# Will this change to a Trainium2 kernel pass its check?

The kernel runs 3 model parts in a row (gptneo, difft, gpt2xl) on the 8 cores of one Trainium2 chip. It is written with Tile and Bass and kept as a source tree under src/, which a build step joins into one file. The check builds it, runs it in the instruction-level simulator with the race detector on, and compares the outputs with a reference. The source before the change passes.

## The change

~~~diff
--- a/src/common/arena.py
+++ b/src/common/arena.py
@@ -22,16 +22,18 @@
         bisect.insort(placed, (at, at + size, born, dies))
         out[name] = at
     return out, max((p[1] for p in placed), default=0)
-def pack(rows, limit=0, tries=80):
+def pack(rows, limit=0, tries=400):
     rng = random.Random(1)
-    weight = {n: (d - b + 1) * size for n, (size, b, d) in rows.items()}
-    best = None
-    for i in range(tries):
-        names = sorted(rows, key=lambda n: (-weight[n] * (rng.uniform(0.3, 1.0) if i else 1.0), n))
-        got = place(rows, names)
-        best = got if best is None or got[1] < best[1] else best
+    names = sorted(rows, key=lambda n: (-(rows[n][2] - rows[n][1] + 1) * rows[n][0], n))
+    best = place(rows, names)
+    for _ in range(tries):
         if best[1] <= limit:
             break
+        got = place(rows, names)
+        best = got if got[1] < best[1] else best
+        top = max(names, key=lambda n: got[0][n] + rows[n][0])
+        at = names.index(top)
+        names.insert(rng.randrange(at) if at else 0, names.pop(at))
     return best
 def spans(order):
     first, last = {"start": -1, "end": len(order)}, {"start": -1, "end": len(order)}
--- a/src/common/ctx.py
+++ b/src/common/ctx.py
@@ -1,4 +1,5 @@
 from src.common.world import ACT, ALU
+LAST = {}
 class Ctx:
     def __init__(self, tc, ins, outs, arena):
         self.tc, self.nc, self.ins, self.outs, self.arena = tc, tc.nc, ins, outs, arena
@@ -21,5 +22,5 @@
         return nc.vector.tensor_scalar(out=out, in0=in_, scalar1=scale, scalar2=bias, op0=ALU.mult, op1=ALU.add)
 def chain(nc, out, pairs, first=True, last=True):
     for i, (lhsT, rhs) in enumerate(pairs):
-        nc.tensor.matmul(out, lhsT=lhsT, rhs=rhs, start=first and i == 0, stop=last and i == len(pairs) - 1)
+        LAST["pe"] = nc.tensor.matmul(out, lhsT=lhsT, rhs=rhs, start=first and i == 0, stop=last and i == len(pairs) - 1)
 
--- a/src/common/partial.py
+++ b/src/common/partial.py
@@ -10,7 +10,7 @@
     return out
 def shaped(ps, act):
     return ps if act.ndim == 2 else ps.rearrange("p (r o) -> p r o", r=act.shape[1])
-def run(k, chunk, w, acts, tiles, name, pieces, on="aav"):
+def run(k, chunk, w, acts, tiles, name, pieces, on="a"):
     nc, a = k.nc, k.arena
     n = chunk.tokens
     per = tiles // pieces
--- a/src/common/rows.py
+++ b/src/common/rows.py
@@ -15,5 +15,6 @@
     width = rows.shape[1]
     whole = nc.dram_tensor(f"{chunk.name}_whole", [chunk.tokens, width], BF16)
     rows_to_root(k, whole[:, :], rows, stream, chunk.blocks)
+    yield
     nc.sync.dma_start(out=out[chunk.span, :], in_=whole[:, :])
 
--- a/src/common/stream.py
+++ b/src/common/stream.py
@@ -1,3 +1,5 @@
+from concourse import mybir
+from src.common.ctx import LAST
 RING = 16
 DESCRIPTOR = 1024
 class Weight:
@@ -12,28 +14,35 @@
 class Ring:
     def __init__(self, tc, name, count=RING):
         self.tc, self.sems, self.turn = tc, [tc.alloc_semaphore(f"{name}{i}") for i in range(count)], 0
-    def send(self, tiles, transfers):
+    def send(self, tiles, transfers, cap=DESCRIPTOR, after=None):
         sem = self.sems[self.turn % len(self.sems)]
         self.turn += 1
-        with self.tc.tile_critical(done={(sem, 16 * len(transfers)): tiles}):
+        with self.tc.tile_critical(done={(sem, 16 * len(transfers)): tiles}) as section:
             for engine, out, src in transfers:
-                engine.dma_start(out=out, in_=src, max_dma_last_dim=DESCRIPTOR).then_inc(sem, 16)
+                engine.dma_start(out=out, in_=src, max_dma_last_dim=cap).then_inc(sem, 16)
+        if after is not None:
+            wait = mybir.DependencyInfo(mybir.DependencyClass.Sync, mybir.DependencyReason.DATA)
+            self.tc.add_manual_dep(section, after.ins.name, wait, reason="a load that starts no earlier, to leave the DMA engines to the exchanges")
 class Stream:
     def __init__(self, k):
         self.k, self.lists, self.ring, self.weights = k, {}, Ring(k.tc, "load"), {}
-    def add(self, name, *sources):
-        self.lists[name] = sources
+    def add(self, name, *sources, turned=False, cap=DESCRIPTOR):
+        self.lists[name] = sources, turned, cap
     def issue(self, name):
         nc, a = self.k.nc, self.k.arena
         tiles, at, each = [], 0, None
+        sources, turned, cap = self.lists.pop(name)
         while f"{name}.{len(tiles)}" in a.table:
             piece = f"{name}.{len(tiles)}"
             tile, (p, kt, _) = a.new(piece), a.table[piece][0]
             each = each or kt
             transfers, col = [], 0
-            for src in self.lists[name]:
+            for src in sources:
                 cols = slice(col, col + src.shape[1])
                 col = cols.stop
+                if turned:
+                    transfers.append((nc.sync, tile[:, :, cols], src.rearrange("(p k) c -> p k c", p=p)[:, at : at + kt, :]))
+                    continue
                 full = min(kt, src.shape[0] // p - at)
                 step = full if src.shape[1] * 2 <= DESCRIPTOR else 1
                 for i in range(0, full, step or 1):
@@ -42,9 +51,8 @@
                 if full < kt:
                     rest = src.shape[0] - (at + full) * p
                     transfers.append((nc.sync, tile[:rest, full, cols], src[(at + full) * p :, :]))
-            self.ring.send([tile], transfers)
+            self.ring.send([tile], transfers, cap, LAST.get("pe"))
             tiles.append(tile)
             at += kt
         self.weights[name] = Weight(tiles, each)
-        del self.lists[name]
 
--- a/src/common/vectors.py
+++ b/src/common/vectors.py
@@ -1,23 +1,22 @@
 from src.common.world import BF16, F32
-ROWS = 3
+ROWS = 2
 TILES = {f"vec_rows{i}": ([128, 128], BF16, "start", "vec.turn") for i in range(ROWS)} | {f"vec_cols{i}": ([128, 128], F32, "start", "end") for i in range(ROWS)}
 class Vectors:
     def __init__(self, k):
         self.k, self.at = k, {}
-    def load(self, ring, tile, sources):
+    def load(self, tile, sources):
         k = self.k
-        rows, r, transfers = k.arena.new(f"vec_rows{tile}"), 0, []
+        rows, r, dma = k.arena.new(f"vec_rows{tile}"), 0, k.nc.gpsimd.dma_start
         k.nc.gpsimd.memset(rows[:], 0.0)
         for name, src in sources.items():
             full, rest = divmod(src.shape[0], 128)
             n = full + (rest > 0)
             self.at[name] = (tile, r, n)
-            transfers.append((k.nc.scalar, rows[r : r + full, :], src[: full * 128].rearrange("(k p) -> k p", p=128)))
+            dma(out=rows[r : r + full, :], in_=src[: full * 128].rearrange("(k p) -> k p", p=128))
             if rest:
-                transfers.append((k.nc.scalar, rows[r + full : r + n, :rest], src[full * 128 :].rearrange("(p k) -> k p", k=1)))
+                dma(out=rows[r + full : r + n, :rest], in_=src[full * 128 :].rearrange("(p k) -> k p", k=1))
             r += n
         assert r <= 128
-        ring.send([rows], transfers)
     def turn(self, tile):
         k = self.k
         ps = k.arena.bank("tp", [128, 128], BF16)
--- a/src/difft/finish.py
+++ b/src/difft/finish.py
@@ -5,10 +5,9 @@
     n = chunk.name
     y = a.new(f"{n}_y")
     yield from total.add_parts(k, f"{n}2", KT, PIECES[letter], a.get(f"{n}_x1"), y)
-    yield
     r = a.new(f"{n}_rows")
     yield from rows.to_rows(k, y[:], r[:], KT)
     if after:
         after(r)
-    rows.to_output(k, chunk, r[:], k.outs[1], n)
+    yield from rows.to_output(k, chunk, r[:], k.outs[1], n)
 
--- a/src/difft/plan.py
+++ b/src/difft/plan.py
@@ -16,7 +16,7 @@
     "d_cos": ([128, 4, 48], BF16, "d.const", every("qkv")),
     "d_sin": ([128, 4, 48], BF16, "d.const", every("qkv")),
     "d_h": ([128, KT, 128], BF16, "dA.qkv", every("qkv"), 2),
-    "d_rope": ([128, 2, 384], F32, "dA.qkv", every("qkv"), 2),
+    "d_rope": ([128, 2, 384], F32, "dA.qkv", every("qkv")),
     "d_qk": ([128, 2 * PAIR, DQ], BF16, "dA.qkv", every("qkv"), 2),
     "d_qT": ([DQ, PAIR, 512], BF16, "dA.qkv", every("attn")),
     "d_kT": ([DQ, PAIR, 512], BF16, "dA.qkv", every("attn")),
--- a/src/difft/proj.py
+++ b/src/difft/proj.py
@@ -7,7 +7,7 @@
     n = chunk.name
     mixT = a.get(f"{n}_mixT")
     acts = [mixT[:, c].rearrange("p r j t -> p (r j t)") for c in range(PAIR)]
-    yield from partial.run(k, chunk, k.w["d_wo"], acts, KT, f"{n}1", PIECES[letter])
+    yield from partial.run(k, chunk, k.w["d_wo"], acts, KT, f"{n}1", PIECES[letter], "av")
 def mid(k, letter, y):
     a, chunk = k.arena, CHUNKS[letter]
     n = chunk.name
--- a/src/gpt2xl/cache.py
+++ b/src/gpt2xl/cache.py
@@ -1,15 +1,18 @@
+from src.common.ctx import LAST
 from src.common.world import BF16
 from src.gpt2xl.config import DH, HEADS, PAIRS, SEQS
 from src.gpt2xl.plan import P
 HALF = SEQS // 2
-def load_keys(k, half):
+def load_keys(k, ring, half):
     src = k.ins[P + "k_past"][half * HALF : (half + 1) * HALF].rearrange("b h s e -> s (b h) e")
-    k.nc.sync.dma_start(out=k.arena.new("x_k")[:], in_=src)
-def load_values(k):
-    t = k.arena.new("x_v")
+    t = k.arena.new("x_k")
+    ring.send([t], [(k.nc.sync, t[:], src)], after=LAST.get("pe"))
+def load_values(k, ring):
+    t, transfers = k.arena.new("x_v"), []
     for b in range(0, SEQS, HALF):
         src = k.ins[P + "v_past"][b : b + HALF].rearrange("b h s e -> s (b h) e")
-        k.nc.sync.dma_start(out=t[:, b * HEADS : (b + HALF) * HEADS, :], in_=src)
+        transfers.append((k.nc.sync, t[:, b * HEADS : (b + HALF) * HEADS, :], src))
+    ring.send([t], transfers, after=LAST.get("pe"))
 def heads_of(j, b):
     at = b * HEADS + 2 * j
     return slice(at, at + (2 if j < PAIRS - 1 else 1))
@@ -17,7 +20,7 @@
     for j in range(PAIRS):
         for b in range(SEQS):
             yield j * SEQS + b, heads_of(j, b)
-def transpose_keys(k):
+def transpose_keys(k, ring):
     nc, a = k.nc, k.arena
     kT = a.new("x_kT")
     view = kT[:].rearrange("p (j b) s -> p j b s", b=SEQS)
@@ -33,6 +36,6 @@
                     nc.tensor.transpose(ps[:wide, j - j0, b, :], raw[:, heads, :].rearrange("s h e -> s (h e)"), a.get("ident")[:])
             k.evac(view[:wide, j0 : pairs.stop, half * HALF : (half + 1) * HALF, :], ps[:wide], on="a")
             if half == 0 and pairs.stop == PAIRS:
-                load_keys(k, 1)
+                load_keys(k, ring, 1)
             yield
 
--- a/src/gptneo/finish.py
+++ b/src/gptneo/finish.py
@@ -11,5 +11,5 @@
     yield
     r = a.new(f"{n}_rows")
     yield from rows.to_rows(k, y[:], r[:], KT)
-    rows.to_output(k, chunk, r[:], k.outs[0], n)
+    yield from rows.to_output(k, chunk, r[:], k.outs[0], n)
 
--- a/src/gptneo/norm.py
+++ b/src/gptneo/norm.py
@@ -2,29 +2,34 @@
 from src.common.rownorm import standardize
 from src.common.world import ALU, BF16, OWN
 from src.gptneo.config import CHUNKS, EPS, KT, WIDTH
-def load(k, ring, blocks=None):
-    for j in range(5) if blocks is None else blocks:
+def load(k, ring, blocks):
+    for j in blocks:
         t = k.arena.new(f"g_x{j}")
-        ring.send([t], [(k.nc.sync, t[:], k.ins["gptneo_x"][j * 128 : (j + 1) * 128, :])])
+        ring.send([t], [(k.nc.sync, t[:], k.ins["gptneo_x"][j * 128 : (j + 1) * 128, :])], cap=4096)
+def load_gains(k, ring):
+    t = k.arena.new("g_gb")
+    ring.send([t], [(k.nc.sync, t[:, i, :], k.ins[f"gptneo_{n}"][:].rearrange("(p k) -> p k", p=128)) for i, n in enumerate(("g_a", "b_a"))])
+    k.nc.scalar.copy(out=k.arena.new("g_gbf")[:], in_=t[:])
 def load_own(k):
     nc, x, t = k.nc, k.ins["gptneo_x"], k.arena.new("g_xown")
-    me = nc.sync.partition_id()
+    me = nc.gpsimd.partition_id()
     for j in range(5):
-        nc.sync.dma_start(out=t[j * OWN : (j + 1) * OWN, :], in_=x[bs.ds(me * OWN + j * 128, OWN), :])
+        nc.gpsimd.dma_start(out=t[j * OWN : (j + 1) * OWN, :], in_=x[bs.ds(me * OWN + j * 128, OWN), :])
+def standard(k, chunk):
+    for j in chunk.range:
+        xn = k.arena.new(f"g_xn{j}")
+        on = "a" if j == chunk.range[-1] else "v"
+        standardize(k, k.arena.get(f"g_x{j}")[:], xn[:], 128, WIDTH, EPS, on, xn[:])
+        yield
 def run(k, chunk):
     nc, a = k.nc, k.arena
-    g, b = k.vec["gptneo_g_a"], k.vec["gptneo_b_a"]
-    rows = []
-    for j in chunk.range:
-        xn = a.new(f"{chunk.name}_xn")
-        standardize(k, a.get(f"g_x{j}")[:], xn[:], 128, WIDTH, EPS, "av"[j != 1], xn[:])
-        rows.append(xn)
-    hT = a.get("g_hT")
+    gb, hT = a.get("g_gbf"), a.get("g_hT")
     for kt in range(KT):
         ps = a.bank(("tp", "at")[kt % 2], [128, chunk.tokens], BF16)
-        for i, xn in enumerate(rows):
-            nc.tensor.transpose(ps[:, i * 128 : (i + 1) * 128], xn[:, kt * 128 : (kt + 1) * 128], a.get("ident")[:])
-        k.evac(hT[:, kt, chunk.span], ps[:], scale=g[:, kt : kt + 1], bias=b[:, kt : kt + 1], on="av"[kt % 2])
+        for i, j in enumerate(chunk.range):
+            xn = a.get(f"g_xn{j}")[:].rearrange("t (p k) -> t k p", k=KT)
+            nc.tensor.transpose(ps[:, i * 128 : (i + 1) * 128], xn[:, kt, :], a.get("ident")[:])
+        k.evac(hT[:, kt, chunk.span], ps[:], scale=gb[:, 0, kt : kt + 1], bias=gb[:, 1, kt : kt + 1], on="av"[kt % 2])
         yield
 def residual(k):
     nc, a = k.nc, k.arena
--- a/src/gptneo/plan.py
+++ b/src/gptneo/plan.py
@@ -3,11 +3,13 @@
 from src.gptneo.config import CHUNKS, DH, HEADS, HIDDEN, KT, MT, PARTS, PIECES, WIDTH
 P = "gptneo_"
 SPEC = {P + n: cut(2, 1) for n in ("w_q", "w_k", "w_v", "w_up")} | {P + n: cut(2, 0) for n in ("w_o", "w_down")} | {P + "b_up": cut(1, 0)}
-VECTORS = ("g_a", "b_a", "b_o", "g_m", "b_m", "b_down", "b_up")
+VECTORS = ("b_o", "g_m", "b_m", "b_down", "b_up")
 COLS = HEADS * DH
 TILES = {
     "g_mean": ([128, 128], F32, "start", "gB.mid"),
-    "g_xown": ([80, WIDTH], BF16, "start", "g.own"),
+    "g_xown": ([80, WIDTH], BF16, "+g_xown", "g.own"),
+    "g_gb": ([128, 2, KT], BF16, "+g_gb", "+g_gb"),
+    "g_gbf": ([128, 2, KT], F32, "+g_gb", "gB.norm"),
     "g_hT": ([128, KT, 640], BF16, "gA.norm", "gB.qkv"),
     "g_qT": ([128, HEADS, 640], BF16, "gA.qkv", "gB.attn"),
     "g_kT": ([128, HEADS, 640], BF16, "gA.qkv", "gB.attn"),
@@ -22,11 +24,12 @@
 TILES |= st.rows("g_wup", [128, KT, HIDDEN], BF16, "gB.up", 4)
 TILES |= st.rows("g_wdown", [128, MT, WIDTH], BF16, ("gB.down", "gC.down"), 4)
 for j in range(5):
-    TILES[f"g_x{j}"] = ([128, WIDTH], BF16, "start", "gA.norm" if j < 2 else "gB.norm")
+    s = "AB"[j >= 2]
+    TILES[f"g_x{j}"] = ([128, WIDTH], BF16, "+g_x01" if j < 2 else "+g_x234", f"g{s}.stat")
+    TILES[f"g_xn{j}"] = ([128, WIDTH], BF16, f"g{s}.stat", f"g{s}.norm")
 for s, c in CHUNKS.items():
     n = c.name
     TILES |= {
-        f"{n}_xn": ([128, WIDTH], BF16, f"{n}.norm", f"{n}.norm", c.blocks),
         f"{n}_res": ([128, c.own, KT], F32, "g.own", "gA.fin" if s == "A" else ("gB.fin", "gC.fin")),
         f"{n}_mixT": ([128, HEADS, 8, c.blocks, 16], BF16, f"{n}.attn", f"{n}.wo"),
         f"{n}_x1": ([128, c.own, KT], F32, f"{n}.mid", f"{n}.mid"),
@@ -42,6 +45,8 @@
     }
     TILES |= partial.rows(f"{n}2", c, KT, PIECES, f"{n}.down", f"{n}.fin")
 def loads(stream, ins):
-    for n in ("w_q", "w_k", "w_v", "w_o", "w_up", "w_down"):
+    for n in ("w_q", "w_k", "w_v"):
+        stream.add("g_" + n.replace("_", ""), ins[P + n], turned=True, cap=4096)
+    for n in ("w_o", "w_up", "w_down"):
         stream.add("g_" + n.replace("_", ""), ins[P + n])
 
--- a/src/gptneo/proj.py
+++ b/src/gptneo/proj.py
@@ -7,7 +7,7 @@
     a, n = k.arena, chunk.name
     mixT = a.get(f"{n}_mixT")
     acts = [mixT[:, h].rearrange("p r j t -> p (r j t)") for h in range(HEADS)]
-    yield from partial.run(k, chunk, k.w["g_wo"], acts, KT, f"{n}1", PIECES)
+    yield from partial.run(k, chunk, k.w["g_wo"], acts, KT, f"{n}1", PIECES, "av")
 def mid(k, chunk):
     nc, a, n = k.nc, k.arena, chunk.name
     res, x1 = a.get(f"{n}_res"), a.new(f"{n}_x1")
--- a/src/order.py
+++ b/src/order.py
@@ -1,44 +1,48 @@
 TEXT = """
-+g_wq +g_wk +g_x +g_wv +g_xown
-gA.norm
-vec.turn
++g_x01 +g_gb +g_wq +g_wk +g_wv +g_x234 +g_xown
+gA.stat gA.norm
+gA.qkv*2 gA.attn*1 gB.stat*1 gA.qkv*1 gA.attn*1 gA.qkv*1 gB.stat*1 gA.qkv*2 gB.stat
 +g_wo +g_wup
-gA.qkv*2 gA.attn*1 gA.qkv*1 gA.attn*1 gA.qkv*3
-gA.attn*1 gB.norm*4 gA.attn*1 gB.norm*4 gA.attn*1 gB.norm*4 gA.attn gB.norm
-g.own d.const
+vec.turn gA.attn*2 gB.norm*5 gA.attn*1 gB.norm*5 gA.attn gB.norm
+g.own
 gA.wo
+gB.qkv*2 gB.attn*1 gB.qkv*1 gA.mid*2 gB.attn*1 gB.qkv*1 gA.mid gB.qkv
 +g_wdown
-gB.qkv*3 gA.mid*2 gB.qkv*1 gB.attn*1 gB.qkv*1 gA.mid gB.attn*1 gB.qkv*1 gB.attn*1 gB.qkv
-gB.attn*1 gA.up*2 gB.attn*1 gA.up*2 gB.attn*1 gA.up*2 gB.attn*1 gA.up*2 gB.attn
+gB.attn*2 gA.up*2 gB.attn*1 gA.up*2 gB.attn*1 gA.up*2 gB.attn*1 gA.up*2 gB.attn
+gB.wo d.const
+gA.up*4
 +d_wqkv +d_wo
-gB.wo
+gA.up*2 gB.mid*1 gA.up gB.mid*1 gA.down*1 gB.mid gA.down*4
 +x_k
-gA.up*6 gB.mid*1 gA.up gA.down*1 gB.mid*1 gA.down*1 gB.mid gA.down
-x.cache*3
-gB.up*4 gA.fin*2 gB.up*2 gA.fin*1 gB.up*2 x.cache*4 gB.up*4 dA.qkv*1 gB.up*2 dA.qkv gB.up
+gA.down
+gB.up*4 gA.fin*2 gB.up*2 gA.fin*1 gB.up*2 x.cache*2 gB.up*2 x.cache*2 gB.up*2 dA.qkv*1 gB.up*2 dA.qkv gB.up
 +d_wgu
-dA.attn*1 gB.down*1 gA.fin dA.attn*1 gB.down*2 dA.attn*1 gB.down*1 x.cache*2 dA.attn gB.down*1 dA.wo gB.down
-gC.down*2 dA.mid*1 gC.down*1 dA.mid gC.down
-+d_wdown +x_v
-gB.fin*2 x.cache gB.fin*1 dA.up*2 gC.fin*2 dA.up gC.fin*1 dA.down
-gB.fin
-+x_wqkv +x_wo
-dB.qkv*2 dA.fin*1 dB.attn*1 dB.qkv dA.fin dB.attn*1
-dC.qkv gC.fin dB.attn*1
-x.bias
+dA.attn*1 gB.down*1 gA.fin*1 dA.attn*1 gB.down*1 gA.fin*1 dA.attn*1 gB.down*1 x.cache*2 dA.attn gB.down*1 dA.wo gB.down
+gA.fin
++d_wdown
+gC.down*1 dA.mid*1 gC.down*1 dA.mid gC.down
+gB.fin*2 x.cache*2 gB.fin*1
+dA.up*2 gC.fin*2 dA.up gC.fin*1 dA.down
+x.cache gB.fin*1
+dB.qkv*2 dA.fin*1 dB.attn*1 dB.qkv dA.fin*1 dB.attn*1 dC.qkv*1 dA.fin*1 gB.fin*1 dB.attn*1 dC.qkv
++x_wqkv +x_wo x.bias
+gC.fin*1 dC.attn*1 dB.attn*1 gB.fin gC.fin*1 x.qkv*1 dC.attn*1 dB.attn dA.fin dC.attn*1
+dB.wo x.qkv dC.attn gC.fin
++x_v
+dC.wo
 +x_wup
-dC.attn*1 dB.attn*1 x.qkv*1 dC.attn*1 dB.attn x.qkv dC.attn*1
+x.attn*2 dB.mid*2 x.attn*2 dB.mid x.attn*1 dC.mid*1 x.attn*1
 +x_wdown
-dB.wo
-dC.attn
-dC.wo
-x.attn*5 dB.mid*2 x.attn*3 dB.mid x.attn dC.mid*1
-x.wo dC.mid
-dB.up*3 x.up*1 dB.up
-dB.down x.up
-dC.up*2 x.down dC.up
+dC.mid x.attn
+dB.up*2 x.wo dB.up
+dC.up
+dB.down
+dC.down
+x.up
 dB.fin*2
-dC.down
+x.down
+dB.fin*2
+dC.fin*3
 dB.fin
 x.fin
 dC.fin
--- a/src/schedule.py
+++ b/src/schedule.py
@@ -4,29 +4,25 @@
 from src.common.arena import Arena
 from src.common.ctx import Ctx
 from src.common.order import parse, play
-from src.common.stream import Ring, Stream
+from src.common.stream import Stream
 from src.common.vectors import Vectors
 from src.common.world import ENGINES
 from src.difft import enter as d_enter
 from src.difft import plan as d_plan
 from src.gpt2xl import enter as x_enter
 from src.gpt2xl import plan as x_plan
-from src.gptneo import norm as g_norm
 from src.gptneo import plan as g_plan
 BANKS = {"mm": (0, 3, 1), "at": (3, 3, 1), "tp": (6, 2, 1)}
-ORDERED = {ENGINES.PE}
+ORDERED = {ENGINES.PE, ENGINES.Activation, ENGINES.DVE, ENGINES.SP}
 def tables():
     return [consts.TILES, rownorm.TILES, colnorm.TILES, rsqrt.TILES, vectors.TILES, g_plan.TILES, d_plan.TILES, x_plan.TILES]
-def constants(k, ring):
+def constants(k):
     ins = k.ins
-    g_norm.load(k, ring, range(2))
     consts.build(k)
     k.vec = Vectors(k)
     named = lambda layer, names: {layer + n: ins[layer + n] for n in names}
-    k.vec.load(ring, 0, named(g_plan.P, g_plan.VECTORS[:2]))
-    k.vec.load(ring, 1, named(g_plan.P, g_plan.VECTORS[2:]) | named(d_plan.P, d_plan.VECTORS))
-    k.vec.load(ring, 2, named(x_plan.P, x_plan.VECTORS))
-    k.vec.turn(0)
+    k.vec.load(0, named(g_plan.P, g_plan.VECTORS) | named(d_plan.P, d_plan.VECTORS))
+    k.vec.load(1, named(x_plan.P, x_plan.VECTORS))
     consts.averager(k, "g_mean", 2048)
 def run(tc, ins, outs):
     places = parse(order.TEXT)
@@ -40,6 +36,6 @@
             loads(stream, ins)
         stack.enter_context(tc.manual_schedule(engines=ORDERED))
         with tc.nc.named_scope("start"):
-            constants(k, Ring(tc, "first", 10))
+            constants(k)
         play(k, places, stages.make(k, stream))
 
--- a/src/stages.py
+++ b/src/stages.py
@@ -31,6 +31,8 @@
     if what == "fin":
         return g_finish.run(k, letter, lambda: d_enter.Entry(k, letter, handed(k, letter)))
     chunk = G_CHUNKS[letter]
+    if what == "stat":
+        return g_norm.standard(k, chunk)
     if what == "norm":
         return g_norm.run(k, chunk)
     if what == "qkv":
@@ -59,11 +61,11 @@
         return d_mlp.down(k, letter)
     if what == "fin":
         return d_finish.run(k, letter, (lambda rows: x_enter.tokens(k, rows)) if letter == "A" else None)
-def gpt2xl(k, what):
+def gpt2xl(k, stream, what):
     if what == "bias":
         return once(lambda: (x_enter.constants(k), x_enter.biases(k)))
     if what == "cache":
-        return x_cache.transpose_keys(k)
+        return x_cache.transpose_keys(k, stream.ring)
     if what == "qkv":
         return x_enter.run(k)
     if what == "attn":
@@ -77,14 +79,18 @@
     if what == "fin":
         return x_mlp.finish(k)
 def load(k, stream, tile):
-    if tile == "g_x":
+    if tile == "g_x01":
+        return g_norm.load(k, stream.ring, range(2))
+    if tile == "g_x234":
         return g_norm.load(k, stream.ring, range(2, 5))
+    if tile == "g_gb":
+        return g_norm.load_gains(k, stream.ring)
     if tile == "g_xown":
         return g_norm.load_own(k)
     if tile == "x_k":
-        return x_cache.load_keys(k, 0)
+        return x_cache.load_keys(k, stream.ring, 0)
     if tile == "x_v":
-        return x_cache.load_values(k)
+        return x_cache.load_values(k, stream.ring)
     return stream.issue(tile)
 def make(k, stream):
     def stage(name):
@@ -92,11 +98,11 @@
             return once(lambda: load(k, stream, name[1:]))
         head, what = name.split(".")
         if head == "vec":
-            return once(lambda: (k.vec.turn(1), k.vec.turn(2)))
+            return once(lambda: (k.vec.turn(0), k.vec.turn(1)))
         if name == "d.const":
             return once(lambda: d_enter.constants(k))
         if head == "x":
-            return gpt2xl(k, what)
+            return gpt2xl(k, stream, what)
         letter = head[1:]
         return (gptneo if head[0] == "g" else difft)(k, letter, what)
     return stage
~~~

## Review

The change alters placement, engine orders, the load ring, a LAST dependency and the order text. How does src/common/arena.py place tiles, compute lifetimes, and build each tile when new is called, including the limit on bytes?

~~~text
$ cat -n src/common/arena.py | sed -n '1,79p'
1	import bisect
2	import math
3	import random
4	from concourse import mybir
5	from src.common.world import F32
6	ALIGN = 32
7	BANK = 2048
8	CAPACITY = 212_800
9	def size_of(shape, dtype, bufs):
10	    per = math.prod(shape[1:]) * mybir.dt.size(dtype)
11	    return (per + ALIGN - 1) // ALIGN * ALIGN * bufs
12	def place(rows, names):
13	    placed, out = [], {}
14	    for name in names:
15	        size, born, dies = rows[name]
16	        at = 0
17	        for off, end, b, d in placed:
18	            if b <= dies and born <= d:
19	                if off - at >= size:
20	                    break
21	                at = max(at, end)
22	        bisect.insort(placed, (at, at + size, born, dies))
23	        out[name] = at
24	    return out, max((p[1] for p in placed), default=0)
25	def pack(rows, limit=0, tries=80):
26	    rng = random.Random(1)
27	    weight = {n: (d - b + 1) * size for n, (size, b, d) in rows.items()}
28	    best = None
29	    for i in range(tries):
30	        names = sorted(rows, key=lambda n: (-weight[n] * (rng.uniform(0.3, 1.0) if i else 1.0), n))
31	        got = place(rows, names)
32	        best = got if best is None or got[1] < best[1] else best
33	        if best[1] <= limit:
34	            break
35	    return best
36	def spans(order):
37	    first, last = {"start": -1, "end": len(order)}, {"start": -1, "end": len(order)}
38	    for i, (stage, _) in enumerate(order):
39	        first.setdefault(stage, i)
40	        last[stage] = i
41	    return first, last
42	def rows_of(order, tables):
43	    first, last = spans(order)
44	    table, rows = {}, {}
45	    for part in tables:
46	        for name, (shape, dtype, born, dies, *rest) in part.items():
47	            assert name not in table, name
48	            bufs = rest[0] if rest else 1
49	            table[name] = (shape, dtype, bufs)
50	            end = max(last[d] for d in (dies if isinstance(dies, tuple) else (dies,)))
51	            rows[name] = (size_of(shape, dtype, bufs), first[born], end)
52	            assert first[born] <= end, name
53	    return table, rows
54	class Arena:
55	    def __init__(self, tc, order, tables, banks):
56	        self.tc, self.banks, self.last = tc, banks, {}
57	        self.table, rows = rows_of(order, tables)
58	        self.offsets, self.high = pack(rows, CAPACITY)
59	        assert self.high <= CAPACITY, f"arena: {self.high} bytes of {CAPACITY}"
60	    def open(self, stack):
61	        self.sb = stack.enter_context(self.tc.tile_pool(name="arena", bufs=1))
62	        self.ps = stack.enter_context(self.tc.psum_pool(name="banks", bufs=1))
63	    def new(self, name):
64	        shape, dtype, bufs = self.table[name]
65	        tile = self.sb.tile(list(shape), dtype, name=name, tag=name, bufs=bufs, offset=self.offsets[name])
66	        self.last[name] = tile
67	        return tile
68	    def get(self, name):
69	        return self.last[name] if name in self.last else self.new(name)
70	    def bank(self, group, shape, dtype):
71	        first, count, each = self.banks[group]
72	        flat = self.ps.tile([128, each * BANK // 4], F32, name=f"ps_{group}", tag=group, bufs=count, offset=first * BANK)
73	        if dtype != F32:
74	            flat = flat[:].bitcast(dtype)
75	        flat = flat[: shape[0], : math.prod(shape[1:])]
76	        if len(shape) == 2:
77	            return flat
78	        names = "abcd"[: len(shape) - 1]
79	        return flat.rearrange(f"p ({' '.join(names)}) -> p {' '.join(names)}", **dict(zip(names, shape[1:])))
~~~

arena.py showed that placement uses spans of stages against CAPACITY of 212800 and asserts at line 59, and that get falls back to new. In the diff of stream.py each send takes the next of 16 semaphores with a done count of 16 per transfer. Which pages and lines of docs/ describe tile_critical, manual_schedule, manual dependencies and the ordering of engines by Tile?

~~~text
$ grep -rnE 'tile_critical|manual_schedule|add_manual_dep|offset=|manual_dep' docs
(library or docs, not printed)
~~~

The grep pointed to 02-tile.md lines 48 and 118 to 194. What do lines 114 to 193 of 02-tile.md ask of a critical section with done counts, and of manual order?

~~~text
$ cat -n docs/trainium-docs/programming-models/02-tile.md | sed -n '114,193p'
(library or docs, not printed)
~~~

Lines 153 to 157 of 02-tile.md, with item 7 on line 174, showed that in a section with done= Tile adds waits for the body's instructions, and that this core's increment of a listed semaphore is held back until the section before has reached its count; increments from other cores are not. What is the whole order in src/order.py before the change, so that each changed run of stages can be set beside it?

~~~text
$ cat -n src/order.py | sed -n '1,45p'
1	TEXT = """
2	+g_wq +g_wk +g_x +g_wv +g_xown
3	gA.norm
4	vec.turn
5	+g_wo +g_wup
6	gA.qkv*2 gA.attn*1 gA.qkv*1 gA.attn*1 gA.qkv*3
7	gA.attn*1 gB.norm*4 gA.attn*1 gB.norm*4 gA.attn*1 gB.norm*4 gA.attn gB.norm
8	g.own d.const
9	gA.wo
10	+g_wdown
11	gB.qkv*3 gA.mid*2 gB.qkv*1 gB.attn*1 gB.qkv*1 gA.mid gB.attn*1 gB.qkv*1 gB.attn*1 gB.qkv
12	gB.attn*1 gA.up*2 gB.attn*1 gA.up*2 gB.attn*1 gA.up*2 gB.attn*1 gA.up*2 gB.attn
13	+d_wqkv +d_wo
14	gB.wo
15	+x_k
16	gA.up*6 gB.mid*1 gA.up gA.down*1 gB.mid*1 gA.down*1 gB.mid gA.down
17	x.cache*3
18	gB.up*4 gA.fin*2 gB.up*2 gA.fin*1 gB.up*2 x.cache*4 gB.up*4 dA.qkv*1 gB.up*2 dA.qkv gB.up
19	+d_wgu
20	dA.attn*1 gB.down*1 gA.fin dA.attn*1 gB.down*2 dA.attn*1 gB.down*1 x.cache*2 dA.attn gB.down*1 dA.wo gB.down
21	gC.down*2 dA.mid*1 gC.down*1 dA.mid gC.down
22	+d_wdown +x_v
23	gB.fin*2 x.cache gB.fin*1 dA.up*2 gC.fin*2 dA.up gC.fin*1 dA.down
24	gB.fin
25	+x_wqkv +x_wo
26	dB.qkv*2 dA.fin*1 dB.attn*1 dB.qkv dA.fin dB.attn*1
27	dC.qkv gC.fin dB.attn*1
28	x.bias
29	+x_wup
30	dC.attn*1 dB.attn*1 x.qkv*1 dC.attn*1 dB.attn x.qkv dC.attn*1
31	+x_wdown
32	dB.wo
33	dC.attn
34	dC.wo
35	x.attn*5 dB.mid*2 x.attn*3 dB.mid x.attn dC.mid*1
36	x.wo dC.mid
37	dB.up*3 x.up*1 dB.up
38	dB.down x.up
39	dC.up*2 x.down dC.up
40	dB.fin*2
41	dC.down
42	dB.fin
43	x.fin
44	dC.fin
45	"""
~~~

How does src/common/order.py parse and play a stage with a count, and what does it refuse when a generator has steps left or has too few?

~~~text
$ cat -n src/common/order.py | sed -n '1,23p'
1	def parse(text):
2	    out = []
3	    for line in text.strip().split("\n"):
4	        for word in line.split("#")[0].split():
5	            stage, _, n = word.partition("*")
6	            out.append((stage, int(n) if n else None))
7	    return out
8	def play(k, order, stages):
9	    live = {}
10	    for stage, n in order:
11	        with k.nc.named_scope(stage.lstrip("+")):
12	            if stage not in live:
13	                live[stage] = stages(stage)
14	            count = 0
15	            while n is None or count < n:
16	                try:
17	                    next(live[stage])
18	                except StopIteration:
19	                    live[stage] = None
20	                    break
21	                count += 1
22	    for stage, g in live.items():
23	        assert g is None or next(g, "done") == "done", f"order: {stage} is not finished"
~~~

play raises at line 17 when a stage is named again after its end was met, and at line 23 when a stage has steps left. What does src/common/total.py do with the parts that arrive, and at which steps does it yield?

~~~text
$ cat -n src/common/total.py | sed -n '1,14p'
1	from src.common.ctx import chain
2	from src.common.world import ALU, F32
3	def add_parts(k, name, tiles, pieces, res, out, then=None):
4	    nc, a = k.nc, k.arena
5	    own, per = out.shape[1], tiles // pieces
6	    for piece in range(pieces):
7	        got = a.get(f"{name}_got{piece}")
8	        ps = a.bank("mm", [128, per, own], F32)
9	        chain(nc, ps.rearrange("p m t -> p (m t)"), [(a.get("ident")[:], got[:, r, :]) for r in range(8)])
10	        ms = slice(piece * per, (piece + 1) * per)
11	        nc.vector.tensor_tensor(out=out[:, :, ms], in0=ps.rearrange("p m t -> p t m"), in1=res[:, :, ms], op=ALU.add)
12	        if then:
13	            then(ms)
14	        yield
~~~

What does src/common/rows.py send to the root, and where does the output copy lie against it?

~~~text
$ cat -n src/common/rows.py | sed -n '1,18p'
1	from src.common.exchange import rows_to_root
2	from src.common.world import BF16
3	def to_rows(k, y, rows, tiles):
4	    nc, a = k.nc, k.arena
5	    own = y.shape[1]
6	    for m0 in range(0, tiles, 8):
7	        n = min(8, tiles - m0)
8	        ps = a.bank("tp", [own, n * 128], BF16)
9	        for i in range(n):
10	            nc.tensor.transpose(ps[:, i * 128 : (i + 1) * 128], y[:, :, m0 + i], a.get("ident")[:])
11	        k.evac(rows[:, m0 * 128 : (m0 + n) * 128], ps, on="a")
12	        yield
13	def to_output(k, chunk, rows, out, stream):
14	    nc = k.nc
15	    width = rows.shape[1]
16	    whole = nc.dram_tensor(f"{chunk.name}_whole", [chunk.tokens, width], BF16)
17	    rows_to_root(k, whole[:, :], rows, stream, chunk.blocks)
18	    nc.sync.dma_start(out=out[chunk.span, :], in_=whole[:, :])
~~~

rows.py showed to_output sending rows into a DRAM tensor and copying on nc.sync at line 18. What does src/gpt2xl/enter.py do for bias constants, for tokens and for qkv, and which tiles does it take?

~~~text
$ cat -n src/gpt2xl/enter.py | sed -n '1,38p'
1	from src.common.ctx import chain
2	from src.common.exchange import gather_tokens, scatter_sequences
3	from src.common.world import ALU, F32
4	from src.gpt2xl.config import COLS, KT, SCALE, TOKENS, WIDTH, rows_of
5	from src.gpt2xl.norm import norm
6	from src.gpt2xl.plan import P
7	def constants(k):
8	    nc, a = k.nc, k.arena
9	    half = a.new("x_half")
10	    nc.gpsimd.memset(half[:], 0.0)
11	    nc.gpsimd.memset(half[:64, 0:1], SCALE)
12	    nc.gpsimd.memset(half[64:, 1:2], SCALE)
13	def biases(k):
14	    nc, a, ins = k.nc, k.arena, k.ins
15	    t = a.new("x_bqkv")
16	    for i, n in enumerate(("b_q", "b_k", "b_v")):
17	        nc.gpsimd.dma_start(out=t[:, i * COLS : (i + 1) * COLS], in_=ins[P + n][:].partition_broadcast(TOKENS))
18	    for t, n in (("x_bo", "b_o"), ("x_bdown", "b_down")):
19	        nc.sync.dma_start(out=a.new(t)[:], in_=ins[P + n][:].partition_broadcast(TOKENS))
20	def tokens(k, rows):
21	    a = k.arena
22	    gather_tokens(k, a.new("x_in")[:, :1536], rows[1::2, :], "x")
23	def run(k):
24	    nc, a = k.nc, k.arena
25	    x, res = a.get("x_in"), a.new("x_res")
26	    nc.vector.tensor_copy(out=x[:, 1536:], in_=x[:, :64])
27	    nc.gpsimd.tensor_tensor(out=res[:], in0=x[:TOKENS], in1=a.get("x_bo")[:], op=ALU.add)
28	    h = norm(k, x[:TOKENS], P + "g_a", P + "b_a")
29	    yield
30	    w, out = k.w["x_wqkv"], a.new("x_qkv")
31	    for lo in range(0, 3 * COLS, 300):
32	        ps = a.bank("mm", [TOKENS, 300], F32)
33	        chain(nc, ps[:], [(h[: rows_of(kt), kt, :], w(kt)[: rows_of(kt), lo : lo + 300]) for kt in range(KT)])
34	        nc.vector.tensor_tensor(out=out[:, lo : lo + 300], in0=ps[:], in1=a.get("x_bqkv")[:, lo : lo + 300], op=ALU.add)
35	        yield
36	    mine = a.new("x_mine")
37	    nc.gpsimd.memset(mine[:, 3 * WIDTH :], 0.0)
38	    scatter_sequences(k, mine[:, : 3 * WIDTH], out[:], "x")
~~~

enter.py line 22 allocates x_in in tokens and fills its first 1536 columns, and line 25 takes it with get in x.qkv; the new order gives dA.fin three steps before x.qkv*1. Which KT and PIECES["A"] does src/difft/config.py set?

~~~text
$ cat -n src/difft/config.py | sed -n '1,8p'
1	from src.common.world import Chunk
2	WIDTH, KT = 1536, 12
3	PAIR, DQ, DV = 2, 96, 192
4	HIDDEN, MT = 512, 4
5	EPS, SCALE, HEAD_GAIN, CUT = 1e-05, 0.102062073, 0.4, 0.6
6	CHUNKS = {"A": Chunk("dA", 0, 1), "B": Chunk("dB", 1, 2), "C": Chunk("dC", 3, 1)}
7	PIECES = {"A": 1, "B": 2, "C": 1}
8	WIDEST = max(c.tokens for c in CHUNKS.values())
~~~

At which yields of src/difft/finish.py before the change does the call of after stand, which fills the first 1536 columns of x_in for letter A?

~~~text
$ cat -n src/difft/finish.py | sed -n '1,13p'
1	from src.common import rows, total
2	from src.difft.config import CHUNKS, KT, PIECES
3	def run(k, letter, after=None):
4	    a, chunk = k.arena, CHUNKS[letter]
5	    n = chunk.name
6	    y = a.new(f"{n}_y")
7	    yield from total.add_parts(k, f"{n}2", KT, PIECES[letter], a.get(f"{n}_x1"), y)
8	    yield
9	    r = a.new(f"{n}_rows")
10	    yield from rows.to_rows(k, y[:], r[:], KT)
11	    if after:
12	        after(r)
13	    rows.to_output(k, chunk, r[:], k.outs[1], n)
~~~

config.py line 7 sets PIECES["A"] to 1 and KT is 12, so, with the yield of old finish.py line 8 removed by the change, three steps of dA.fin end at the second yield of to_rows, ahead of after at old line 12. Which lines of src/ name x_in or x_enter.tokens, so that every writer and reader of that tile is on one list?

~~~text
$ grep -rnE 'x_in|\.tokens\(|gather_tokens' src
src/stages.py:61:        return d_finish.run(k, letter, (lambda rows: x_enter.tokens(k, rows)) if letter == "A" else None)
src/common/exchange.py:14:def gather_tokens(k, got, sent, stream):
src/gpt2xl/plan.py:19:    "x_in": ([64, WIDTH], BF16, "dA.fin", "x.qkv"),
src/gpt2xl/enter.py:2:from src.common.exchange import gather_tokens, scatter_sequences
src/gpt2xl/enter.py:22:    gather_tokens(k, a.new("x_in")[:, :1536], rows[1::2, :], "x")
src/gpt2xl/enter.py:25:    x, res = a.get("x_in"), a.new("x_res")
~~~

enter.py lines 22 and 25 are the sole places in src/ that take x_in. Which library lines check uninitialized reads, and does a refusal at build stand among them?

~~~text
$ grep -rnE '[Uu]ninitiali[sz]ed.{0,12}[Rr]ead|[Rr]eads?.{0,20}uninitiali[sz]ed|require_finite' lib/concourse
(library or docs, not printed)
~~~

The last grep showed that check_uninitialized_reads defaults to true in timeline_sim.py line 176 and bass_interp_rust.pyi line 453; its 40 printed lines of 43 showed no refusal at build. The question for the check: does the read of x_in at enter.py line 26 stop the changed kernel?

## Verdict

1. The change moves x.qkv*1 ahead of the bare dA.fin in the order. Before, order.py line 26 ended dA.fin before x.qkv*1 on line 30.
2. dA.fin gets three steps before x.qkv*1. PIECES["A"] is 1 (difft/config.py line 7), so add_parts yields 1 time; to_rows yields 2 times, for m0 = 0 and 8 with KT = 12. Even without the removed yield, 1 + 2 = 3 steps stop at the last yield of to_rows. The call after(r) (old finish.py line 12) needs the fourth step.
3. That call is tokens, which allocates x_in and fills its first 1536 columns (enter.py line 22). At x.qkv*1, line 25 takes x_in with get; arena.py line 69 then makes a new tile. Line 26 copies x[:, :64], which nothing has written. The bytes are unwritten or belong to an earlier tile; the simulator likely stops there. This weighs most.
4. Load ring: by 02-tile.md line 157, with done= this core's increment of a listed semaphore is held back until the section before has reached its count; send lists its semaphore, so reuse of 16 semaphores is closed.
5. Turned weights: the row split (p k) matches the split of g_xn and of the gains.
6. Open: the packed size against 212800 (arena.py line 59), LAST if the kernel is built more than once, and the ACT, DVE and SP orders across cores.

Forecast: bad read.

## The check

~~~text
tile_stack_gptneo_difft_gpt2xl.py: 45 modules, 1492 lines
E   concourse.bass_interp.WorkerFailure: Worker process crashed during simulation: 1 (exit code 1), 2 (exit code 1), 3 (exit code 1), 4 (exit code 1), 5 (exit code 1), 6 (exit code 1), 7 (exit code 1)
E   Worker 1 raised RuntimeError: Attempt to read data for sbuf tensor x_in_3196 (id: 293) accessed memory that's potentially conflicting with
E     - g_wdown.3_1050 (debug: Some(OpDebugInfo(OpDebugInfoData { op_name: None, tensorizer_id: None, filename: Some("tile_stack_gptneo_difft_gpt2xl.py"), lineno: Some(106), bass_funcname: Some("common_arena__Arena.new"), kernel_name: Some("test_tile_stack_gptneo_difft_gpt2xl:timed_kernel/g_wdown"), 
E    [len(self.mem_ids) = 396]
E   caused by RuntimeError: in instruction I-3198: OpDebugInfo(OpDebugInfoData { op_name: None, tensorizer_id: None, filename: Some("tile_stack_gptneo_difft_gpt2xl.py"), lineno: Some(1046), bass_funcname: Some("gpt2xl_enter__run"), kernel_name: Some("test_tile_stack_gptneo_difft_gpt2xl:timed_kernel/x.qkv"), 
E   (The other workers' errors are in this exception's `raised`, and on stderr.)
1 failed
~~~

## Finding the cause

The check confirmed the bad read: x_in in x.qkv met bytes last written through g_wdown.3. On which lines of the changed src/order.py do dA.fin and x.qkv stand, and how many steps come before x.qkv*1?

~~~text
$ grep -rnE 'dA\.fin|x\.qkv|gC\.down' src/order.py
23:gC.down*1 dA.mid*1 gC.down*1 dA.mid gC.down
27:dB.qkv*2 dA.fin*1 dB.attn*1 dB.qkv dA.fin*1 dB.attn*1 dC.qkv*1 dA.fin*1 gB.fin*1 dB.attn*1 dC.qkv
29:gC.fin*1 dC.attn*1 dB.attn*1 gB.fin gC.fin*1 x.qkv*1 dC.attn*1 dB.attn dA.fin dC.attn*1
30:dB.wo x.qkv dC.attn gC.fin
~~~

At which step does the changed src/difft/finish.py call after, counted from the yields of add_parts and to_rows?

~~~text
$ cat -n src/difft/finish.py | sed -n '1,13p'
1	from src.common import rows, total
2	from src.difft.config import CHUNKS, KT, PIECES
3	def run(k, letter, after=None):
4	    a, chunk = k.arena, CHUNKS[letter]
5	    n = chunk.name
6	    y = a.new(f"{n}_y")
7	    yield from total.add_parts(k, f"{n}2", KT, PIECES[letter], a.get(f"{n}_x1"), y)
8	    r = a.new(f"{n}_rows")
9	    yield from rows.to_rows(k, y[:], r[:], KT)
10	    if after:
11	        after(r)
12	    yield from rows.to_output(k, chunk, r[:], k.outs[1], n)
~~~

order.py showed three dA.fin steps on line 27 and x.qkv*1 on line 29 ahead of the bare dA.fin; finish.py showed after on line 11, past three yields. Does one further step on line 27 let the check pass?

The message names x_in, read by instruction I-3198 in x.qkv, on bytes last written through g_wdown.3. Changed order.py line 27 gives dA.fin three steps; line 29 plays x.qkv*1 before the bare dA.fin. PIECES["A"] is 1 and KT is 12, so add_parts yields 1 time and to_rows 2 times: 1 + 2 = 3, and dA.fin rests before after(r) on line 11 of changed finish.py. That call runs tokens (enter.py line 22), which allocates x_in and fills its first 1536 columns. At enter.py line 25, get finds no x_in and makes one with new, so the copy on line 26 reads leftovers of g_wdown.3. The changed order text set this off: formerly the bare dA.fin came first.

~~~diff
--- a/src/order.py
+++ b/src/order.py
@@ -24,7 +24,7 @@
 gB.fin*2 x.cache*2 gB.fin*1
 dA.up*2 gC.fin*2 dA.up gC.fin*1 dA.down
 x.cache gB.fin*1
-dB.qkv*2 dA.fin*1 dB.attn*1 dB.qkv dA.fin*1 dB.attn*1 dC.qkv*1 dA.fin*1 gB.fin*1 dB.attn*1 dC.qkv
+dB.qkv*2 dA.fin*1 dB.attn*1 dB.qkv dA.fin*1 dB.attn*1 dC.qkv*1 dA.fin*2 gB.fin*1 dB.attn*1 dC.qkv
 +x_wqkv +x_wo x.bias
 gC.fin*1 dC.attn*1 dB.attn*1 gB.fin gC.fin*1 x.qkv*1 dC.attn*1 dB.attn dA.fin dC.attn*1
 dB.wo x.qkv dC.attn gC.fin
~~~

The fourth step of dA.fin calls tokens and starts the send to the root before x.qkv*1, and the bare dA.fin still issues the output copy later. Stage spans and offsets stay the same. The check likely passes.

~~~text
tile_stack_gptneo_difft_gpt2xl.py: 45 modules, 1492 lines
Relative error of output 0 in the simulator: 4.206e-03
Relative error of output 1 in the simulator: 5.975e-03
Relative error of output 2 in the simulator: 7.247e-03
1 passed
~~~

## Why

In src/order.py, the changed text plays three steps of dA.fin before x.qkv*1. With PIECES["A"] = 1 and KT = 12, add_parts yields once and to_rows twice, so dA.fin rests just before after(r) in src/difft/finish.py. That call runs tokens, which allocates x_in and sends into its first 1536 columns. x.qkv*1 in src/gpt2xl/enter.py therefore gets a fresh x_in and reads it unfilled; the failed run names x_in and g_wdown.3. Changing the third dA.fin*1 on line 27 to dA.fin*2 was the sole edit, and that run passed, which isolates the missing step.

In these versions, x.qkv*1 failed when the dA.fin steps before it stopped short of tokens; the source before the change and the version that passed both reach tokens before x.qkv*1.

Read before the verdict: src/common/arena.py:1-79, docs/trainium-docs/programming-models/02-tile.md:114-193, src/order.py:1-45, src/common/order.py:1-23, src/common/total.py:1-14, src/common/rows.py:1-18, src/gpt2xl/enter.py:1-38, src/difft/config.py:1-8, src/difft/finish.py:1-13.
